# Will this change to a Trainium2 kernel pass its check?

The kernel runs 3 model parts in a row (sana, mpt1b, qwenmoe) on the 8 cores of one Trainium2 chip. It is written with Tile and Bass and kept as a source tree under src/, which a build step joins into one file. The check builds it, runs it in the instruction-level simulator with the race detector on, and compares the outputs with a reference. The source before the change passes.

## The change

~~~diff
--- a/src/common/ln_cols.py
+++ b/src/common/ln_cols.py
@@ -74,8 +74,8 @@
     nc.vector.tensor_scalar(square, mv[:, i, 1:2], EPS[0], None, ALU.add).then_inc(v, 1)
     nc.gpsimd.wait_ge(v, 2 * (s.tiles + i) + 2)
     inverse_root_on_pool(k, b[s.tag + "r"][:, i : i + 1], square).then_inc(k.sem("mid_p"), 1)
-def scale_weight(k, s, chunks, gain):
+def scale_weight(k, engine, chunks, gain):
     for j, w in enumerate(chunks):
         g = k.buf["cols"][:, gain + j : gain + j + 1]
-        k.nc.gpsimd.tensor_scalar(w, w, g, None, ALU.mult).then_inc(k.sem("mid_g"), 1)
+        engine.tensor_scalar(w, w, g, None, ALU.mult).then_inc(k.sem("mid_g"), 1)
 
--- a/src/mpt1b/ln_mid.py
+++ b/src/mpt1b/ln_mid.py
@@ -18,8 +18,7 @@
     b = k.buf
     ln_cols.turn(k, NORM, i, b["m.zs"], b["m.h2O"][:, i, :])
     gather_rows(k, b["m.h2T"][:, i].rearrange("p (r g) f -> p r (g f)", g=2), b["m.h2O"][:, i, :], arrival(k, "mh2", i))
-def scale_weight(k):
-    for j in range(4):
-        k.nc.gpsimd.wait_ge(filled(k, f"m.up{j}"), 16)
-        ln_cols.scale_weight(k, NORM, [k.buf[f"m.up{j}"][:, c, :] for c in range(4)], G_M + 4 * j)
+def scale_weight(k, j):
+    k.nc.vector.wait_ge(filled(k, f"m.up{j}"), 16)
+    ln_cols.scale_weight(k, k.nc.vector, [k.buf[f"m.up{j}"][:, c, :] for c in range(4)], G_M + 4 * j)
 
--- a/src/sana/up.py
+++ b/src/sana/up.py
@@ -7,7 +7,6 @@
 from src.common.stream import filled
 from src.sana.config import B_M, B_UP, BIAS, BLOCKS, BROW_PARTS, CHUNKS, COLS, F_UP, G_M, UP
 from src.sana.dense import product
-from src.sana.ln_mid import NORM
 from src.sana.plan import COL_PARTS, COL_RESTS
 def clear(k):
     k.nc.vector.memset(k.buf["hidR"][:], 0.0)
@@ -25,7 +24,7 @@
     nc.scalar.wait_ge(k.full[SIDE], BIAS + 1)
     nc.scalar.copy(b["bvec"][:], k.bank[SIDE][:, 0:COLS]).then_inc(k.free[SIDE], 1)
     nc.gpsimd.wait_ge(k.full[SIDE], BIAS + 1)
-    ln_cols.scale_weight(k, NORM, [w[:, c, :] for c in range(CHUNKS)], G_M)
+    ln_cols.scale_weight(k, nc.gpsimd, [w[:, c, :] for c in range(CHUNKS)], G_M)
 def step(k, t):
     nc, b, n = k.nc, k.buf, UP + t
     if t == 0:
--- a/src/schedule.py
+++ b/src/schedule.py
@@ -103,8 +103,7 @@
         else:
             alibi.load(k, t - 2)
         project.values(k, t)
-        if t == 0:
-            consts.turn_vectors(k, 1)
+    consts.turn_vectors(k, 1)
     up.prepare(k)
     k.nc.gpsimd.wait_ge(k.sem("door"), 16)
     project.query(k, 0)
@@ -171,7 +170,6 @@
     for i in range(1, 4):
         down.step(k, i)
 def mpt_attention(k):
-    m_ln_mid.scale_weight(k)
     m_ln_in.measure(k, 0)
     m_ln_in.normalize(k, 0)
     pe.warm(k, 24, 4)
@@ -184,13 +182,16 @@
         qkv.keys(k, i)
         if i:
             attend.score(k, i - 1)
+            m_ln_mid.scale_weight(k, i - 1)
         if i < 2:
             m_ln_in.turn(k, i + 1)
         qkv.values(k, i)
         qkv.turn(k, i)
         if i:
             attend.mix(k, i - 1)
+    m_ln_mid.scale_weight(k, 2)
     attend.score(k, 2)
+    m_ln_mid.scale_weight(k, 3)
     m_out.step(k, 0)
     q_rows.send_residual(k)
     attend.mix(k, 2)
~~~

## Review

The diff moves the four m_ln_mid.scale_weight steps to the vector engine, which still increments mid_g, and moves consts.turn_vectors(k, 1) behind its loop. Which lines of src/ wait on mid_g or increment it, and which lines name turn_vectors, scale_weight, mid_g or the m.up tiles?

~~~text
$ grep -rnE 'mid_g|turn_vectors|scale_weight|m\.up' src
src/mpt1b/ln_mid.py:21:def scale_weight(k):
src/mpt1b/ln_mid.py:23:        k.nc.gpsimd.wait_ge(filled(k, f"m.up{j}"), 16)
src/mpt1b/ln_mid.py:24:        ln_cols.scale_weight(k, NORM, [k.buf[f"m.up{j}"][:, c, :] for c in range(4)], G_M + 4 * j)
src/mpt1b/plan.py:69:    up = [(f"m.up{j}", narrow(2 + j), (4, MID), _chunks(w[512 * j : 512 * (j + 1), :]), free[j]) for j in range(4)]
src/mpt1b/up.py:11:        nc.tensor.wait_ge(k.sem("mid_g"), NORM.gains + CHUNKS)
src/mpt1b/up.py:13:    pairs = [(b["m.h2T"][:, i, c, :], b[f"m.up{c // 4}"][:, c % 4, 512 * g : 512 * (g + 1)]) for c in range(CHUNKS)]
src/sana/up.py:28:    ln_cols.scale_weight(k, NORM, [w[:, c, :] for c in range(CHUNKS)], G_M)
src/sana/up.py:32:        nc.tensor.wait_ge(k.sem("mid_g"), CHUNKS)
src/schedule.py:88:    consts.turn_vectors(k, 0)
src/schedule.py:107:            consts.turn_vectors(k, 1)
src/schedule.py:174:    m_ln_mid.scale_weight(k)
src/common/consts.py:63:def turn_vectors(k, part):
src/common/ln_cols.py:77:def scale_weight(k, s, chunks, gain):
src/common/ln_cols.py:80:        k.nc.gpsimd.tensor_scalar(w, w, g, None, ALU.mult).then_inc(k.sem("mid_g"), 1)
~~~

The grep showed mid_g incremented at ln_cols.py:80 and waited on at mpt1b/up.py:11 and sana/up.py:32, and turn_vectors called at schedule.py:88 and 107. From the schedule hunks: what order do the steps around lines 88 to 147 give, and what lies between the old and the new place of turn_vectors(k, 1)?

~~~text
$ cat -n src/schedule.py | sed -n '76,155p'
76	    stream.issue(k, loads[2:3])
77	    out.load(k)
78	    out.add_bias(k)
79	    stream.issue(k, loads[3:])
80	def sana_attention(k):
81	    acts.use(k, acts.LOG_EXP)
82	    state.clear(k)
83	    ln_mid.clear(k)
84	    up.clear(k)
85	    ln_in.measure(k, 0)
86	    consts.cast_tables(k)
87	    ln_in.normalize(k, 0)
88	    consts.turn_vectors(k, 0)
89	    ln_in.turn(k, 0)
90	    ln_in.measure(k, 1)
91	    consts.load_vectors(k, 1)
92	    dense.load_rows(k)
93	    pe.warm(k, 20, 1)
94	    for t in range(4):
95	        project.keys(k, t)
96	        if t < 3:
97	            ln_in.normalize(k, t + 1)
98	            ln_in.turn(k, t + 1)
99	        if t == 2:
100	            ln_mid.share_means(k)
101	        if t < 2:
102	            ln_in.measure(k, t + 2)
103	        else:
104	            alibi.load(k, t - 2)
105	        project.values(k, t)
106	        if t == 0:
107	            consts.turn_vectors(k, 1)
108	    up.prepare(k)
109	    k.nc.gpsimd.wait_ge(k.sem("door"), 16)
110	    project.query(k, 0)
111	    state.gather(k)
112	    project.query(k, 1)
113	    project.turn_query(k, 0)
114	    mix.attend(k, 0)
115	    project.query(k, 2)
116	    mix.turn(k, 0)
117	    project.turn_query(k, 1)
118	    mix.attend(k, 1)
119	    project.query(k, 3)
120	    mix.turn(k, 1)
121	    project.turn_query(k, 2)
122	    mix.attend(k, 2)
123	    project.turn_query(k, 3)
124	    mix.turn(k, 2)
125	    mix.attend(k, 3)
126	    mix.turn(k, 3)
127	    ln_mid.put_means(k)
128	    alibi.make(k)
129	def sana_mlp(k):
130	    acts.use(k, acts.GELU)
131	    keys.turn(k, 0)
132	    pe.warm(k, 10, 4)
133	    out.step(k, 0)
134	    m_ln_mid.share_means(k)
135	    out.step(k, 1)
136	    ln_mid.turn(k, 0)
137	    out.share(k, 0)
138	    out.step(k, 2)
139	    ln_mid.turn(k, 1)
140	    out.share(k, 1)
141	    out.step(k, 3)
142	    ln_mid.turn(k, 2)
143	    out.share(k, 2)
144	    keys.turn(k, 1)
145	    ln_mid.turn(k, 3)
146	    out.share(k, 3)
147	    ln_mid.root(k, 0)
148	    up.step(k, 0)
149	    m_ln_mid.put_means(k)
150	    keys.turn(k, 2)
151	    ln_mid.root(k, 1)
152	    up.step(k, 1)
153	    up.turn(k, 0)
154	    ln_mid.root(k, 2)
155	    keys.turn(k, 3)
~~~

The same grep placed the definition of turn_vectors at consts.py:63. Which engines, banks, semaphore counts and column tiles does turn_vectors use for parts 0 and 1, and who waits for its results in this file?

~~~text
$ cat -n src/common/consts.py | sed -n '1,80p'
1	import numpy as np
2	from src.common.arena import SIDE
3	from src.common.kit import BF, F32, P
4	from src.common.pe import flip
5	VECTORS = (
6	    (("sana_g_a", 0, 2240), ("sana_b_a", 18, 2240)),
7	    (("sana_g_m", 36, 0), ("sana_b_m", 54, 0), ("mpt1b_g_a", 72, 2048), ("mpt1b_g_m", 88, 2048), ("qwenmoe_g_a", 104, 2048)),
8	)
9	FIRST, ROWS, PARTS = (0, 36), (36, 84), (4, 11)
10	BUFFERS = {
11	    "ident": ("keep", 0, (P, P), BF),
12	    "ones": ("keep", 256, (P, P), BF),
13	    "cols": ("keep", 512, (P, 120), F32),
14	    "eps": ("keep", 992, (P, 4), F32),
15	    "vecs0": ("work", 30208, (ROWS[0], P), BF),
16	    "vecs1": ("work", 29952, (ROWS[1], P), BF),
17	    "smask": ("keep", 1120, (P, 132), BF),
18	    "delta": ("keep", 17504, (P, 16, 16), BF),
19	    "pick": ("keep", 18016, (P, 16), BF),
20	    "tables": ("work", 27808, (P, 532), F32),
21	}
22	EPS = (1e-5, 1e-6, -0.5)
23	def tables(k):
24	    heads, one = np.arange(P) // 32, np.eye(16)
25	    same = np.concatenate([heads[:, None] == heads[None, :], heads[:, None] == np.arange(4)[None, :]], axis=1)
26	    columns = [np.eye(P), same, np.tile(one.reshape(1, -1), (P, 1)), np.tile(one, (8, 1))]
27	    k.table["tables"] = k.nc.inline_tensor(np.concatenate(columns, axis=1).astype(np.float32), name="tables")
28	def fill(k):
29	    nc, b = k.nc, k.buf
30	    for part in range(2):
31	        last = nc.vector.memset(b[f"vecs{part}"][:], 0.0)
32	    last.then_inc(k.sem("const"), 1)
33	    nc.vector.memset(b["ones"][:], 1.0)
34	    for i, e in enumerate(EPS):
35	        last = nc.vector.memset(b["eps"][:, i : i + 1], e)
36	    last.then_inc(k.sem("const"), 1)
37	def load_vectors(k, part):
38	    nc, rows = k.nc, k.buf[f"vecs{part}"]
39	    nc.scalar.wait_ge(k.sem("const"), 1)
40	    for name, column, length in VECTORS[part]:
41	        row, whole, source = column - FIRST[part], length // P, k.ins[name]
42	        parts = [(rows[row : row + whole, :], source[0 : whole * P].rearrange("(k p) -> k p", p=P))]
43	        if not length:
44	            per = source.rearrange("(r f) -> r f", r=8)
45	            parts = [(rows[row + g : row + 16 : 2, :], per[:, P * g : P * (g + 1)]) for g in range(2)]
46	            for h, w in ((0, 16), (1, 8)):
47	                out = rows[row + 16 + h : row + 17 + h, :].rearrange("o (r p) -> o r p", r=8)[:, :, 0:w]
48	                parts.append((out, per[:, 256 + 16 * h : 256 + 16 * h + w].unsqueeze(0)))
49	        if length % P:
50	            parts.append((rows[row + whole : row + whole + 1, 0 : length % P], source[whole * P : length].unsqueeze(0)))
51	        for out, in_ in parts:
52	            nc.scalar.dma_start(out=out, in_=in_).then_inc(k.sem(f"vecs{part}"), 16)
53	def load_tables(k):
54	    k.nc.scalar.dma_start(out=k.buf["tables"][:], in_=k.table["tables"][:, :]).then_inc(k.sem("tables"), 16)
55	def cast_tables(k):
56	    nc, b = k.nc, k.buf
57	    nc.vector.wait_ge(k.sem("tables"), 16)
58	    at = 0
59	    for name, width in (("ident", P), ("smask", 132), ("delta", 256), ("pick", 16)):
60	        out = b[name][:].rearrange("p a c -> p (a c)") if name == "delta" else b[name][:]
61	        nc.vector.tensor_copy(out, b["tables"][:, at : at + width]).then_inc(k.sem("cast"), 1)
62	        at += width
63	def turn_vectors(k, part):
64	    nc, b = k.nc, k.buf
65	    nc.tensor.wait_ge(k.sem("cast"), 1)
66	    nc.tensor.wait_ge(k.sem(f"vecs{part}"), 16 * PARTS[part])
67	    bank, n = k.bank[SIDE][:].bitcast(BF), ROWS[part]
68	    if part:
69	        nc.tensor.wait_ge(k.free[SIDE], part)
70	    flip(nc, bank, [b[f"vecs{part}"][:, :]], b["ident"]).then_inc(k.full[SIDE], 1)
71	    nc.vector.wait_ge(k.full[SIDE], part + 1)
72	    out = b["cols"][:, FIRST[part] : FIRST[part] + n]
73	    nc.vector.tensor_copy(out, bank[:, 0:n]).then_inc(k.free[SIDE], 1)
~~~

The same grep placed a caller of scale_weight at sana/up.py:28 and a waiter on mid_g at line 32. Which tile, bank and gain columns does this block use in prepare, and what guards each of them on the tensor, scalar and pool engines?

~~~text
$ cat -n src/sana/up.py | sed -n '1,60p'
1	from src.common import ln_cols
2	from src.common.arena import SIDE
3	from src.common.exchange import arrival
4	from src.common.kit import ACT, ALU, P
5	from src.common.outbox import post, turn_out
6	from src.common.pe import chain
7	from src.common.stream import filled
8	from src.sana.config import B_M, B_UP, BIAS, BLOCKS, BROW_PARTS, CHUNKS, COLS, F_UP, G_M, UP
9	from src.sana.dense import product
10	from src.sana.ln_mid import NORM
11	from src.sana.plan import COL_PARTS, COL_RESTS
12	def clear(k):
13	    k.nc.vector.memset(k.buf["hidR"][:], 0.0)
14	def prepare(k):
15	    nc, b, w = k.nc, k.buf, k.buf["sana.wup"]
16	    nc.vector.tensor_copy(b["bcol"][:], b["cols"][:, B_M : B_M + CHUNKS]).then_inc(k.sem("bcol"), 1)
17	    nc.tensor.wait_ge(k.sem("bcol"), 1)
18	    nc.tensor.wait_ge(filled(k, "sana.wup"), 16 * COL_PARTS)
19	    nc.tensor.wait_ge(k.sem("rest.sana.wup"), 16 * COL_RESTS)
20	    nc.tensor.wait_ge(k.sem("brow"), 16 * BROW_PARTS)
21	    nc.tensor.wait_ge(k.free[SIDE], BIAS)
22	    pairs = [(b["bcol"][:, c : c + 1].to_broadcast([P, P]), w[:, c, :]) for c in range(CHUNKS)]
23	    pairs.append((b["ones"][0:1, :], b["brow"][0:1, B_UP : B_UP + COLS]))
24	    chain(nc, k.bank[SIDE][:, 0:COLS], pairs).then_inc(k.full[SIDE], 1)
25	    nc.scalar.wait_ge(k.full[SIDE], BIAS + 1)
26	    nc.scalar.copy(b["bvec"][:], k.bank[SIDE][:, 0:COLS]).then_inc(k.free[SIDE], 1)
27	    nc.gpsimd.wait_ge(k.full[SIDE], BIAS + 1)
28	    ln_cols.scale_weight(k, NORM, [w[:, c, :] for c in range(CHUNKS)], G_M)
29	def step(k, t):
30	    nc, b, n = k.nc, k.buf, UP + t
31	    if t == 0:
32	        nc.tensor.wait_ge(k.sem("mid_g"), CHUNKS)
33	    nc.tensor.wait_ge(arrival(k, "h2", t), 32)
34	    acc = product(k, n, t, "h2T", "sana.wup", COL_PARTS)
35	    ut = b["ut"][:, t % 2, :]
36	    nc.vector.wait_ge(k.sem("mid_p"), t + 1)
37	    if t >= 2:
38	        nc.vector.wait_ge(k.sem("up_h"), t - 1)
39	    nc.vector.wait_ge(k.full[n % 4], n // 4 + 1)
40	    nc.vector.scalar_tensor_tensor(ut, acc, b["midr"][:, t : t + 1], b["bvec"][:], ALU.mult, ALU.add).then_inc(k.free[n % 4], 1)
41	    if t >= 2:
42	        m = F_UP[t - 2]
43	        nc.scalar.wait_ge(k.full[4 + m % 3], m // 3 + 1)
44	    nc.scalar.wait_ge(k.free[n % 4], n // 4 + 1)
45	    nc.scalar.activation(b["hs"][:, t % 2, 0:COLS], ut, ACT.Gelu_apprx_tanh).then_inc(k.sem("up_h"), 1)
46	def turn(k, t):
47	    nc, b = k.nc, k.buf
48	    m = F_UP[t]
49	    nc.tensor.wait_ge(k.sem("up_h"), t + 1)
50	    bank = turn_out(k, m, b["hs"][:, t % 2, :], BLOCKS)
51	    nc.vector.wait_ge(k.full[4 + m % 3], m // 3 + 1)
52	    nc.vector.tensor_copy(b["hidO"][:, t, :], bank[:, 0:256])
53	    nc.vector.tensor_copy(b["hidR"][0:24, t, :], bank[0:24, 256:384]).then_inc(k.free[4 + m % 3], 1)
54	    nc.gpsimd.wait_ge(k.free[4 + m % 3], m // 3 + 1)
55	    post(k, b["hidT"], b["hidO"], b["hidR"], "hid", t)
56	def wait_input(k, engine):
57	    for t in range(4):
58	        engine.wait_ge(arrival(k, "h2", t), 32)
~~~

Turn_vectors waits for cast and vecs1, flips into bank SIDE and copies to cols[36:120] on vector (consts.py:65-73); vecs1 is 84 rows of 128 BF at work 29952. Nothing in up.py:14-28 places sana.wup. Which tiles of src/ lie in the work region near byte 29952, the region where a longer life of vecs1 could collide?

~~~text
$ grep -rnE '"work"|def work|work =' src
src/mpt1b/plan.py:28:    "mmidws": ("work", 34720, (P, CHUNKS), F32),
src/mpt1b/plan.py:29:    "mmidwm": ("work", 34784, (P, CHUNKS), F32),
src/mpt1b/plan.py:30:    "mmidwb": ("work", 34848, (P, CHUNKS), F32),
src/mpt1b/plan.py:31:    "mmidwg": ("work", 34912, (P, 8, CHUNKS), F32),
src/mpt1b/plan.py:32:    "mmidmean": ("work", 35456, (P, TILES), F32),
src/mpt1b/plan.py:36:    "m.qkT": ("work", 0, (P, 4, TILES * P), BF),
src/mpt1b/plan.py:37:    "m.v": ("work", 3072, (P, TILES, COLS), BF),
src/mpt1b/plan.py:38:    "m.s": ("work", 4608, (P, 2, 384), F32),
src/mpt1b/plan.py:39:    "m.p": ("work", 7680, (P, 2, 384), BF),
src/mpt1b/plan.py:40:    "m.pT": ("work", 9216, (P, 2, 384), BF),
src/mpt1b/plan.py:41:    "m.mixO": ("work", 10976, (P, TILES, COLS), BF),
src/mpt1b/plan.py:42:    "m.zs": ("work", 14048, (P, 2, COLS), BF),
src/mpt1b/plan.py:43:    "m.h2O": ("work", 15200, (P, TILES, COLS), BF),
src/mpt1b/plan.py:44:    "m.z": ("work", 24736, (P, 2, DIM), BF),
src/mpt1b/plan.py:45:    "m.gap": ("work", 24736, (P, 2, 384), F32),
src/mpt1b/plan.py:46:    "m.qk": ("work", 32928, (P, 2, 512), BF),
src/mpt1b/plan.py:53:    "m.ys": ("work", 12512, (P, TILES, COLS), BF),
src/mpt1b/plan.py:54:    "m.hid": ("work", 32928, (P, 2, 512), BF),
src/mpt1b/plan.py:55:    "m.hidT": ("work", 16736, (P, TILES, 8, P), BF),
src/mpt1b/plan.py:71:    places = (narrow(6), narrow(7), ("work", 24736), narrow(0))
src/qwenmoe/plan.py:17:    "q.rows": ("work", 8192, (TOKENS, 2048), BF),
src/qwenmoe/plan.py:23:    "q.s": ("work", 10240, (TOKENS, 4, 2, 64), F32),
src/qwenmoe/plan.py:24:    "q.rot": ("work", 8192, (TOKENS, 4, 2, 64), F32),
src/qwenmoe/plan.py:26:    "q.qm": ("work", 22880, (P, 2, TOKENS, TOKENS), BF),
src/qwenmoe/plan.py:42:    "q.pm": ("work", 0, (P, 4, TOKENS, TOKENS), BF),
src/qwenmoe/plan.py:43:    "q.mx": ("work", 2048, (TOKENS, COLS), BF),
src/qwenmoe/plan.py:44:    "q.mixO": ("work", 2560, (P, 32), BF),
src/qwenmoe/plan.py:45:    "q.ys": ("work", 3136, (TOKENS, COLS), BF),
src/qwenmoe/plan.py:46:    "q.y2": ("work", 3648, (TOKENS, 8, COLS), BF),
src/qwenmoe/plan.py:60:    places = {"q": (narrow(10), mpt.V[2]), "k": (narrow(11), mpt.OUT[2]), "v": (("work", 0), mpt.ATTEND[2] + 1)}
src/sana/plan.py:32:    "bvec": ("work", 30464, (P, COLS), F32),
src/sana/plan.py:33:    "ut": ("work", 31584, (P, 2, COLS), F32),
src/sana/plan.py:34:    "midwg": ("work", 33824, (P, 8, 19), F32),
src/sana/plan.py:35:    "midws": ("work", 34432, (P, 19), F32),
src/sana/plan.py:36:    "midwm": ("work", 34528, (P, 19), F32),
src/sana/plan.py:37:    "midwb": ("work", 34624, (P, 19), F32),
src/sana/plan.py:38:    "bcol": ("work", 35488, (P, CHUNKS), BF),
src/sana/plan.py:39:    "kt": ("work", 0, (P, TILES, HEAD_COLS), BF),
src/sana/plan.py:40:    "vt": ("work", 2304, (P, TILES, HEAD_COLS), BF),
src/sana/plan.py:41:    "qs": ("work", 4608, (P, 2, HEAD_COLS), BF),
(58 lines in all)
~~~

Turn_vectors uses bank SIDE with free count part and full count part + 1 (consts.py:69-73), and up.prepare reads cols on vector (up.py:16) before its tensor wait for free[SIDE] at BIAS (up.py:21). Which other lines of src/ use SIDE, BIAS or the cols tile, and with what counts?

~~~text
$ grep -rnE 'SIDE|BIAS|"cols"|vecs|"bcol"' src
src/mpt1b/down.py:1:from src.common.arena import SIDE
src/mpt1b/down.py:34:    total = k.bank[SIDE][:, 0:COLS]
src/mpt1b/down.py:36:    nc.tensor.wait_ge(k.free[SIDE], REDUCE + i)
src/mpt1b/down.py:37:    chain(nc, total, [(b["ident"][:, :], b["m.got"][:, i % 2, r, :]) for r in range(8)]).then_inc(k.full[SIDE], 1)
src/mpt1b/down.py:38:    nc.vector.wait_ge(k.full[SIDE], REDUCE + i + 1)
src/mpt1b/down.py:39:    nc.vector.tensor_tensor(b["m.ys"][:, i, :], total, b["m.x1"][:, i, :], op=ALU.add).then_inc(k.free[SIDE], 1)
src/mpt1b/down.py:40:    nc.gpsimd.wait_ge(k.free[SIDE], REDUCE + i + 1)
src/mpt1b/config.py:13:TURN, REDUCE, SIDE_END = 4, 7, 10
src/mpt1b/attend.py:1:from src.common.arena import SIDE
src/mpt1b/attend.py:9:    nc.tensor.wait_ge(k.free[SIDE], TURN + i + 1)
src/mpt1b/qkv.py:2:from src.common.arena import SIDE
src/mpt1b/qkv.py:16:        nc.scalar.wait_ge(k.full[SIDE], TURN + i - 1)
src/mpt1b/qkv.py:34:    nc.tensor.wait_ge(k.free[SIDE], TURN + i)
src/mpt1b/qkv.py:35:    bank = k.bank[SIDE][:].bitcast(BF)
src/mpt1b/qkv.py:36:    flip(nc, bank, [b["m.qk"][:, i % 2, P * g : P * (g + 1)] for g in range(4)], b["ident"]).then_inc(k.full[SIDE], 1)
src/mpt1b/qkv.py:37:    nc.vector.wait_ge(k.full[SIDE], TURN + i + 1)
src/mpt1b/qkv.py:39:    nc.vector.tensor_copy(out, bank[:, 0:512].rearrange("p (g f) -> p g f", g=4)).then_inc(k.free[SIDE], 1)
src/qwenmoe/config.py:13:BIAS_PARTS, ANGLE_PARTS = 3, 2
src/qwenmoe/project.py:1:from src.common.arena import SIDE
src/qwenmoe/project.py:6:from src.qwenmoe.config import ANGLE_PARTS, BIAS_PARTS, CHUNKS, COLS, QK, RMS, ROWS, TOKENS, V
src/qwenmoe/project.py:16:    k.nc.sync.wait_ge(k.free[SIDE], REDUCE + 1)
src/qwenmoe/project.py:28:    nc.vector.wait_ge(k.sem("q.bias"), 16 * BIAS_PARTS)
src/qwenmoe/rows.py:47:    gain = b["cols"][:, G_A : G_A + CHUNKS].unsqueeze(2).to_broadcast([P, CHUNKS, TOKENS])
src/sana/mix.py:1:from src.common.arena import SIDE
src/sana/mix.py:9:        nc.tensor.wait_ge(k.free[SIDE], STATE + 1)
src/sana/config.py:12:BIAS, STATE, SIDE_END = 2, 3, 4
src/sana/state.py:1:from src.common.arena import SIDE
src/sana/state.py:7:    nc, b, bank = k.nc, k.buf, k.bank[SIDE]
src/sana/state.py:10:    nc.tensor.wait_ge(k.free[SIDE], STATE)
src/sana/state.py:17:    last.then_inc(k.full[SIDE], 1)
src/sana/state.py:19:    nc.vector.wait_ge(k.full[SIDE], STATE + 1)
src/sana/state.py:24:    last.then_inc(k.free[SIDE], 1)
src/sana/plan.py:38:    "bcol": ("work", 35488, (P, CHUNKS), BF),
src/sana/ln_in.py:2:from src.common.arena import SIDE
src/sana/ln_in.py:19:            engine.wait_ge(k.free[SIDE], 1)
src/sana/up.py:2:from src.common.arena import SIDE
src/sana/up.py:8:from src.sana.config import B_M, B_UP, BIAS, BLOCKS, BROW_PARTS, CHUNKS, COLS, F_UP, G_M, UP
src/sana/up.py:16:    nc.vector.tensor_copy(b["bcol"][:], b["cols"][:, B_M : B_M + CHUNKS]).then_inc(k.sem("bcol"), 1)
src/sana/up.py:17:    nc.tensor.wait_ge(k.sem("bcol"), 1)
src/sana/up.py:21:    nc.tensor.wait_ge(k.free[SIDE], BIAS)
(66 lines in all)
~~~

In up.py:16 vector reads cols without a wait, and after the change its writer at consts.py:73 is the vector instruction before it unless another stands between. From consts.py:73 and up.py:16: what do the docs say on the ordering of dependent instructions of one engine and on the race detector?

~~~text
$ grep -rnE 'same engine|own engine|in order|program order|race detect|pipelin' docs
(library or docs, not printed)
~~~

The SIDE grep showed BIAS = 2 and no cols wait before up.py:16. The work grep printed 40 of its 58 lines, so the neighbours of vecs1 stay unseen in part, bvec at 30464 excepted. The docs grep pointed to 02-vector-engine.md lines 313 to 354 on write visibility and held instructions. Does that text order up.py:16 behind consts.py:73 without a wait?

~~~text
$ cat -n docs/trainium-docs/engines/02-vector-engine.md | sed -n '311,366p'
(library or docs, not printed)
~~~

It does not: for two consecutive vector ops that no semaphore separates, measured on trn2 with ordering left relaxed as by default, the page reports that a copy of the tail of a tile just written saw the writer's last columns stale. A semaphore, one vector op in between or the strict ordering setting each removed this, and in raw bass the semaphore has to be written by hand. From consts.py:73 and up.py:16: which code of lib/concourse decides whether the race detector orders two instructions of one engine?

~~~text
$ grep -rnE '(same.engine|same.queue|same_engine|intervening|program.order|in-order).*|class RaceDetector|def .*race' lib/concourse
(library or docs, not printed)
~~~

The grep showed no line on one engine's order; it pointed to the class RaceDetector at lib/concourse/race_detector.pyi:112, which may carry its rules. For consts.py:73 followed by up.py:16, what do the lines around that class say on an engine's own earlier instructions and on an instruction in between?

~~~text
$ cat -n lib/concourse/race_detector.pyi | sed -n '60,139p'
(library or docs, not printed)
~~~

Those lines of race_detector.pyi showed nothing on one engine's own order. The vector page and 04-gpsimd-engine.md:145 speak of an unwaited pair on one engine. For consts.py:73 before up.py:16: what do docs say the detector reports for a read behind a write of the same engine?

~~~text
$ grep -rnE '[Ss]ame-engine|unwaited|race detector (orders|reports|treats|counts|flags|assumes)' docs
(library or docs, not printed)
~~~

The docs say waits within one engine are often required (01-bass.md:203). For raw Bass on Pool, where an instruction reads partitions that a different Q7 core wrote in the Pool instruction just before, 04-gpsimd-engine.md:144-145 says that the simulator's detector reports the pair when no wait stands between. Still open: the byte range of vecs1 at 29952 and the vector wait for m.up. From mpt1b/plan.py:69 of the first grep: at which points are the m.up loads freed to start, so that the new vector waits could block?

~~~text
$ cat -n src/mpt1b/plan.py | sed -n '22,84p'
22	    "mlnmv": ("keep", 17184, (P, TILES, 2), F32),
23	    "mlntmp": ("keep", 17216, (P, TILES), F32),
24	    "mlnr": ("keep", 17248, (P, TILES), F32),
25	    "mmidmv": ("keep", 17280, (P, TILES, 2), F32),
26	    "mmidtmp": ("keep", 17312, (P, TILES), F32),
27	    "mmidr": ("keep", 17344, (P, TILES), F32),
28	    "mmidws": ("work", 34720, (P, CHUNKS), F32),
29	    "mmidwm": ("work", 34784, (P, CHUNKS), F32),
30	    "mmidwb": ("work", 34848, (P, CHUNKS), F32),
31	    "mmidwg": ("work", 34912, (P, 8, CHUNKS), F32),
32	    "mmidmean": ("work", 35456, (P, TILES), F32),
33	    "m.max": ("keep", 17376, (P, 6), F32),
34	    "m.sum": ("keep", 17408, (P, 6), F32),
35	    "m.inv": ("keep", 17440, (P, 6), F32),
36	    "m.qkT": ("work", 0, (P, 4, TILES * P), BF),
37	    "m.v": ("work", 3072, (P, TILES, COLS), BF),
38	    "m.s": ("work", 4608, (P, 2, 384), F32),
39	    "m.p": ("work", 7680, (P, 2, 384), BF),
40	    "m.pT": ("work", 9216, (P, 2, 384), BF),
41	    "m.mixO": ("work", 10976, (P, TILES, COLS), BF),
42	    "m.zs": ("work", 14048, (P, 2, COLS), BF),
43	    "m.h2O": ("work", 15200, (P, TILES, COLS), BF),
44	    "m.z": ("work", 24736, (P, 2, DIM), BF),
45	    "m.gap": ("work", 24736, (P, 2, 384), F32),
46	    "m.qk": ("work", 32928, (P, 2, 512), BF),
47	}
48	MLP_BUFFERS = {
49	    "m.part": ("b", 0, (P, TILES, DIM), BF),
50	    "m.got": ("ring", NARROW, (P, 2, 8, COLS), BF),
51	    "m.y1_0": ("a", 0, (P, 8, COLS), BF),
52	    "m.y1_1": ("a", 4096, (P, 8, COLS), BF),
53	    "m.ys": ("work", 12512, (P, TILES, COLS), BF),
54	    "m.hid": ("work", 32928, (P, 2, 512), BF),
55	    "m.hidT": ("work", 16736, (P, TILES, 8, P), BF),
56	    "m.y1_2": ("a", 8192, (P, 8, COLS), BF),
57	}
58	def _chunks(source):
59	    return lambda slot: [(slot[:, :, 0 : source.shape[1]], source.rearrange("(c p) n -> p c n", p=P))]
60	def _pieces(source, n):
61	    width = DIM // n
62	    rows = source.rearrange("(c p) n -> p c n", p=P)
63	    return lambda slot: [(slot[:, :, width * j : width * (j + 1)], rows[:, :, width * j : width * (j + 1)]) for j in range(n)]
64	def loads(k):
65	    i, square, more, w = k.ins, (CHUNKS, COLS), (CHUNKS, COLS + 2), k.ins["mpt1b_w_up"]
66	    places = {"v": (10, None), "q": (0, sana.KV + 6), "k": (1, sana.KV + 7), "o": (11, None)}
67	    first = [(f"m.w{n}", narrow(j), more if n == "o" else square, _chunks(i[f"mpt1b_w_{n}"][:, :]), after) for n, (j, after) in places.items()]
68	    free = (sana.QUERY + 3, sana.OUT + 3, sana.OUT + 3, sana.UP + 3)
69	    up = [(f"m.up{j}", narrow(2 + j), (4, MID), _chunks(w[512 * j : 512 * (j + 1), :]), free[j]) for j in range(4)]
70	    w = i["mpt1b_w_down"]
71	    places = (narrow(6), narrow(7), ("work", 24736), narrow(0))
72	    free = (sana.DOWN + 3, sana.DOWN + 3, V[1], QK[2])
73	    down = [(f"m.down{j}", places[j], (2, DIM), _pieces(w[COLS * j : COLS * (j + 1), :], DOWN_PARTS[j]), free[j]) for j in range(4)]
74	    return first, up, down
~~~

The m.up loads are released at sana.QUERY + 3, sana.OUT + 3 twice and sana.UP + 3 (mpt1b/plan.py:68-69), products with sana names, so the new vector waits likely do not block; their issue lines were not read. The looks left the neighbours of vecs1 open. Does the check report the unwaited pair at consts.py:73 and up.py:16?

## Verdict

1. The change moves turn_vectors(k, 1) behind the loop, directly before up.prepare, and moves the four m.up scalings to vector. 2. turn_vectors ends with the vector copy into cols[36:120] (consts.py:72-73). up.prepare begins with the vector copy of cols at B_M into bcol (up.py:16). No wait stands between them; the wait at consts.py:71 is ahead of the write, and tensor's wait for free[SIDE] at up.py:21 does not hold the vector copy. 3. Before, the write came in round t = 0 and rounds 1 to 3 of the loop lay between; their waits likely proved the write finished. Now the pair is adjacent on vector. 4. The vector page (line 325) says that the DRAIN after a vector op does not make a read-after-write on that engine safe, as measured on trn2 in the default relaxed ordering mode with consecutive ops and no semaphore, and leaves the semaphore to the author in raw bass; 01-bass.md:203 calls waits within one engine often required. The detector's own rule for vector was not read, so its report is likely, not proven. 5. mid_g: sana waits for CHUNKS (up.py:32) and mpt1b for NORM.gains + CHUNKS (mpt1b/up.py:11). Vector's increments come in mpt_attention, behind up.py:39 on vector, which needs the product that stands behind tensor's wait; this likely closes it. 6. m.up waits: loads are released at sana products (mpt1b/plan.py:68-69), so a block is unlikely, but their issue was not read. 7. The longer life of vecs1 at work 29952 to 30208 stays open, as its neighbours were not all printed. Step 4 weighs most: a data race on cols.

Forecast: data race.

## The check

~~~text
tile_stack_sana_mpt1b_qwenmoe.py: 42 modules, 1751 lines
E   concourse.bass_interp.WorkerRaceCondition: Worker process crashed during simulation: 1 (exit code 1), 2 (exit code 1), 3 (exit code 1), 4 (exit code 1), 5 (exit code 1), 6 (exit code 1), 7 (exit code 1), 8 (exit code 1)
E   Worker 1 raised bass_rust.RaceCondition: Single-core race (core 0)
E   READ(timed_kernel/cols_96) without proper synchronization with prior op WRITE(timed_kernel/cols_96) which is DVE instruction #89, but this READ is only synchronized with DVE instructions through #86.
E   Prior Instruction I-817 : DVE TensorCopy wait:S[full7]>=2 out=[dt.float32@timed_kernel/cols_96_set+36:[[120, 128], [1, 84]]] in=[dt.bfloat16@bank7_set:[[1024, 128], [1, 84]]]  update:S[free7]++1 layer=timed_kernel
E   Current Instruction I-818 : DVE TensorCopy out=[dt.bfloat16@timed_kernel/bcol_134_set:[[18, 128], [1, 18]]] in=[dt.float32@timed_kernel/cols_96_set+54:[[120, 128], [1, 18]]]  update:S[bcol]++1 layer=timed_kernel
E   Prior WRITE AP: PhysicalAccessPattern(ap=[[120, 128], [1, 84]], offset=36, dtype=dt.float32, dynamic_ap_info=None, memref='timed_kernel/cols_96', memsetref='timed_kernel/cols_96_set', shape_register=None, bass_ap=None)
E   Current READ AP: PhysicalAccessPattern(ap=[[120, 128], [1, 18]], offset=54, dtype=dt.float32, dynamic_ap_info=None, memref='timed_kernel/cols_96', memsetref='timed_kernel/cols_96_set', shape_register=None, bass_ap=None)
E   Shadow view of prior WRITE:441
E   Shadow view of current READ:442
E   Prior Instruction Traceback:
E     File "test_sim_stack_sana_mpt1b_qwenmoe.py", line 1161, in test_tile_stack_sana_mpt1b_qwenmoe
E       _rtest()
E     File "test_sim_stack_sana_mpt1b_qwenmoe.py", line 867, in test_tile_stack_sana_mpt1b_qwenmoe
E       _ret = tile_stack_sana_mpt1b_qwenmoe_kernel(tc, ins, outs)
E     File "src/main.py:8, in tile_stack_sana_mpt1b_qwenmoe_kernel
E       schedule__run(tc, ins, outs)
E     File "src/schedule.py:39, in schedule__run
E       schedule__sana_attention(k)
E     File "src/schedule.py:106, in schedule__sana_attention
E       common_consts__turn_vectors(k, 1)
E     File "src/common/consts.py:73, in common_consts__turn_vectors
E       nc.vector.tensor_copy(out, bank[:, 0:n]).then_inc(k.free[common_arena__SIDE], 1)
E   Current Instruction Traceback:
E     File "test_sim_stack_sana_mpt1b_qwenmoe.py", line 1161, in test_tile_stack_sana_mpt1b_qwenmoe
E       _rtest()
E     File "test_sim_stack_sana_mpt1b_qwenmoe.py", line 867, in test_tile_stack_sana_mpt1b_qwenmoe
E       _ret = tile_stack_sana_mpt1b_qwenmoe_kernel(tc, ins, outs)
E     File "src/main.py:8, in tile_stack_sana_mpt1b_qwenmoe_kernel
E       schedule__run(tc, ins, outs)
E     File "src/schedule.py:39, in schedule__run
E       schedule__sana_attention(k)
E     File "src/schedule.py:107, in schedule__sana_attention
E       sana_up__prepare(k)
E     File "src/sana/up.py:15, in sana_up__prepare
E       nc.vector.tensor_copy(b["bcol"][:], b["cols"][:, sana_config__B_M : sana_config__B_M + sana_config__CHUNKS]).then_inc(k.sem("bcol"), 1)
E   caused by RuntimeError: in instruction I-818: OpDebugInfo(OpDebugInfoData { op_name: None, tensorizer_id: None, filename: Some("tile_stack_sana_mpt1b_qwenmoe.py"), lineno: Some(1430), bass_funcname: Some("sana_up__prepare"), kernel_name: Some("test_tile_stack_sana_mpt1b_qwenmoe:timed_kernel"), 
E   (The other workers' errors are in this exception's `raised`, and on stderr.)
1 failed
~~~

## Finding the cause

The check confirmed the unwaited pair: the read at src/sana/up.py:15 of the new file follows the write at src/common/consts.py:73, synchronised through DVE instruction #86 and not #89. Left open was the longer life of vecs1 at work 29952 to 30208. From the work grep: which tiles of sana/plan.py lie in those bytes?

~~~text
$ cat -n src/sana/plan.py | sed -n '1,80p'
1	import concourse.bass as bass
2	from src.common.kit import BF, F32, P
3	from src.common.stream import wide
4	from src.sana.config import BROW, CHUNKS, COLS, DIM, HEAD_COLS, ONES, REPEATED, TILES
5	CORE = ("core_a", "core_b", "hbm")
6	SHARDS = {
7	    "sana_w_o": (None, CORE), "sana_b_o": (CORE,),
8	    "sana_w_mup": (None, CORE), "sana_b_mup": (CORE,), "sana_w_mdown": (None, CORE), "sana_b_mdown": (CORE,),
9	}
10	BUFFERS = {
11	    "x": ("c", 0, (P, TILES, DIM), BF),
12	    "h": ("a", 0, (P, TILES, CHUNKS, P), BF),
13	    "mixT": ("b", 0, (P, TILES, CHUNKS, P), BF),
14	    "h2T": ("a", 0, (P, TILES, CHUNKS, P), BF),
15	    "hidT": ("b", 0, (P, TILES, CHUNKS, P), BF),
16	    **{f"y0_{t}": ("c", 4480 * t, (P, 8, COLS), BF) for t in range(TILES)},
17	    "brow": ("keep", 1408, (1, BROW), BF),
18	    "bo": ("keep", 2560, (P, COLS), BF),
19	    "xres": ("keep", 4832, (P, TILES, COLS), BF),
20	    "x1": ("keep", 7072, (P, TILES, COLS), F32),
21	    "lnst": ("keep", 11552, (P, TILES, 5, 6), F32),
22	    "lnmv": ("keep", 12032, (P, TILES, 2), F32),
23	    "lntmp": ("keep", 12064, (P, TILES), F32),
24	    "lnr": ("keep", 12096, (P, TILES), F32),
25	    "midst": ("keep", 12128, (P, TILES, 1, 6), F32),
26	    "midgot": ("keep", 12224, (P, TILES, 8, 6), F32),
27	    "midmv": ("keep", 12992, (P, TILES, 2), F32),
28	    "midtmp": ("keep", 13024, (P, TILES), F32),
29	    "midr": ("keep", 13056, (P, TILES), F32),
30	    "midmean": ("keep", 1024, (P, TILES), F32),
31	    "mid0": ("keep", 1056, (P, TILES), F32),
32	    "bvec": ("work", 30464, (P, COLS), F32),
33	    "ut": ("work", 31584, (P, 2, COLS), F32),
34	    "midwg": ("work", 33824, (P, 8, 19), F32),
35	    "midws": ("work", 34432, (P, 19), F32),
36	    "midwm": ("work", 34528, (P, 19), F32),
37	    "midwb": ("work", 34624, (P, 19), F32),
38	    "bcol": ("work", 35488, (P, CHUNKS), BF),
39	    "kt": ("work", 0, (P, TILES, HEAD_COLS), BF),
40	    "vt": ("work", 2304, (P, TILES, HEAD_COLS), BF),
41	    "qs": ("work", 4608, (P, 2, HEAD_COLS), BF),
42	    "qT": ("work", 5760, (P, 3, TILES * P), BF),
43	    "saug": ("work", 8832, (P, 3, 132), BF),
44	    "den": ("work", 9632, (P, 2, 3, 4), F32),
45	    "rec": ("work", 9728, (P, 2, 3, 4), F32),
46	    "ms": ("work", 9824, (P, 2, HEAD_COLS), BF),
47	    "mixO": ("work", 10976, (P, TILES, 256), BF),
48	    "mixR": ("work", 13024, (32, TILES, P), BF),
49	    "zs": ("work", 14048, (P, 2, HEAD_COLS), BF),
50	    "h2O": ("work", 15200, (P, TILES, 256), BF),
51	    "h2R": ("work", 17248, (32, TILES, P), BF),
52	    "hs": ("work", 18272, (P, 2, HEAD_COLS), BF),
53	    "hidO": ("work", 19424, (P, TILES, 256), BF),
54	    "hidR": ("work", 21472, (32, TILES, P), BF),
55	    "ys": ("work", 22496, (P, TILES, COLS), BF),
56	}
57	def first_column(engine, core):
58	    first = core * HEAD_COLS - ((core + 1) >> 3) * REPEATED
59	    return engine.snap(first.with_bounds(min_val=0, max_val=DIM - HEAD_COLS))
60	def _heads(k, source, bias):
61	    def parts(slot):
62	        cols = bass.ds(k.head0, HEAD_COLS)
63	        rows = source[0:2176, cols].rearrange("(k p) c -> p k c", p=P)
64	        last = [(slot[0:ONES, 17, :], source[2176:DIM, cols]), (slot[ONES : ONES + 1, 17, :], bias[cols].unsqueeze(0))]
65	        return [(slot[:, 0:17, :], rows), *last]
66	    return parts
67	def clear_chunks(k):
68	    v, b = k.nc.vector, k.buf
69	    for name in ("sana.wk", "sana.wv", "sana.wq"):
70	        v.memset(b[name][ONES:P, 17, :], 0.0)
71	    v.memset(b["sana.wo"][0:REPEATED, 14, :], 0.0)
72	    for name in ("sana.wup", "sana.wdown"):
73	        v.memset(b[name][96:P, 17, :], 0.0)
74	    v.memset(b["h"][ONES:P, :, 17, :], 0.0).then_inc(k.sem("chunks"), 1)
75	    v.wait_ge(k.sem("chunks"), 1)
76	    v.memset(b["h"][ONES : ONES + 1, :, 17, :], 1.0).then_inc(k.sem("chunks"), 1)
77	def _by_core(source, rows):
78	    n = DIM // rows
79	    per = source[0 : rows * n].rearrange("(r f) c -> r f c", f=rows)
80	    def parts(slot):
~~~

The race message names free7 as the semaphore that consts.py:73 increments, and config.py:12 printed BIAS = 2. A wait on free[SIDE] in prepare is the candidate cure. Which lines of src/common increment or wait on free[SIDE] or full[SIDE], or use bank SIDE?

~~~text
$ grep -rnE 'SIDE\b|SIDE_END' src/common
src/common/arena.py:5:ACC, FLIP, SIDE = (0, 1, 2, 3), (4, 5, 6), 7
src/common/consts.py:2:from src.common.arena import SIDE
src/common/consts.py:67:    bank, n = k.bank[SIDE][:].bitcast(BF), ROWS[part]
src/common/consts.py:69:        nc.tensor.wait_ge(k.free[SIDE], part)
src/common/consts.py:70:    flip(nc, bank, [b[f"vecs{part}"][:, :]], b["ident"]).then_inc(k.full[SIDE], 1)
src/common/consts.py:71:    nc.vector.wait_ge(k.full[SIDE], part + 1)
src/common/consts.py:73:    nc.vector.tensor_copy(out, bank[:, 0:n]).then_inc(k.free[SIDE], 1)
src/common/pe.py:1:from src.common.arena import SIDE
src/common/pe.py:17:    k.nc.tensor.wait_ge(k.free[SIDE], uses)
src/common/pe.py:19:        k.nc.tensor.matmul(k.bank[SIDE][:, 0:128], k.buf["ident"][:], k.buf["ident"][:], start=True, stop=True)
~~~

Before this result came, the bytes of vecs1 and the counts of free[SIDE] stood open. The alibi steps at schedule.py:104 now run before turn_vectors(k, 1). Which tiles does the alibi code declare or load, and where in the arena do they lie?

~~~text
$ grep -rnE '"(keep|work|ring|a|b)", [0-9A-Z]+|dma_start' src/mpt1b/alibi.py
9:        k.nc.scalar.dma_start(out=k.buf["m.gap"][:], in_=k.table["gap"][:, :, :]).then_inc(k.sem("gap"), 16)
12:        k.nc.scalar.dma_start(out=k.buf["m.slope"][:], in_=slope).then_inc(k.sem("gap"), 16)
~~~

In sana/plan.py no tile touches 29952 to 30208 (ys starts at 22496, bvec at 30464), and alibi.py:9 loads m.gap, 24736 plus 2 x 384 x 4 bytes, ending at 27808. The earlier work grep was cut. Which lines of src/ place anything in work from 22000 upward?

~~~text
$ grep -rnE '"work", (2[2-9]|3[0-9])[0-9]{3}' src
src/mpt1b/plan.py:28:    "mmidws": ("work", 34720, (P, CHUNKS), F32),
src/mpt1b/plan.py:29:    "mmidwm": ("work", 34784, (P, CHUNKS), F32),
src/mpt1b/plan.py:30:    "mmidwb": ("work", 34848, (P, CHUNKS), F32),
src/mpt1b/plan.py:31:    "mmidwg": ("work", 34912, (P, 8, CHUNKS), F32),
src/mpt1b/plan.py:32:    "mmidmean": ("work", 35456, (P, TILES), F32),
src/mpt1b/plan.py:44:    "m.z": ("work", 24736, (P, 2, DIM), BF),
src/mpt1b/plan.py:45:    "m.gap": ("work", 24736, (P, 2, 384), F32),
src/mpt1b/plan.py:46:    "m.qk": ("work", 32928, (P, 2, 512), BF),
src/mpt1b/plan.py:54:    "m.hid": ("work", 32928, (P, 2, 512), BF),
src/mpt1b/plan.py:71:    places = (narrow(6), narrow(7), ("work", 24736), narrow(0))
src/qwenmoe/plan.py:26:    "q.qm": ("work", 22880, (P, 2, TOKENS, TOKENS), BF),
src/sana/plan.py:32:    "bvec": ("work", 30464, (P, COLS), F32),
src/sana/plan.py:33:    "ut": ("work", 31584, (P, 2, COLS), F32),
src/sana/plan.py:34:    "midwg": ("work", 33824, (P, 8, 19), F32),
src/sana/plan.py:35:    "midws": ("work", 34432, (P, 19), F32),
src/sana/plan.py:36:    "midwm": ("work", 34528, (P, 19), F32),
src/sana/plan.py:37:    "midwb": ("work", 34624, (P, 19), F32),
src/sana/plan.py:38:    "bcol": ("work", 35488, (P, CHUNKS), BF),
src/sana/plan.py:55:    "ys": ("work", 22496, (P, TILES, COLS), BF),
src/common/consts.py:15:    "vecs0": ("work", 30208, (ROWS[0], P), BF),
src/common/consts.py:16:    "vecs1": ("work", 29952, (ROWS[1], P), BF),
src/common/consts.py:20:    "tables": ("work", 27808, (P, 532), F32),
~~~

The grep shows no tile at 29952 to 30208 but vecs1 and the later m.z and m.down2, so its longer life is safe. Open is the new vector wait for m.up. From the schedule hunk: in which order are the m.up loads and the mpt steps issued around mpt_attention?

~~~text
$ cat -n src/schedule.py | sed -n '146,225p'
146	    ln_mid.root(k, 0)
147	    up.step(k, 0)
148	    m_ln_mid.put_means(k)
149	    keys.turn(k, 2)
150	    ln_mid.root(k, 1)
151	    up.step(k, 1)
152	    up.turn(k, 0)
153	    ln_mid.root(k, 2)
154	    keys.turn(k, 3)
155	    up.step(k, 2)
156	    up.turn(k, 1)
157	    ln_mid.root(k, 3)
158	    keys.turn(k, 4)
159	    up.turn(k, 2)
160	    pe.warm(k, 8, 4)
161	    up.step(k, 3)
162	    keys.turn(k, 5)
163	    up.turn(k, 3)
164	    acts.use(k, acts.LOG_EXP)
165	    pe.warm(k, 8, 4)
166	    down.step(k, 0)
167	    keys.turn(k, 6)
168	    pe.warm(k, 10, 4)
169	    keys.turn(k, 7)
170	    for i in range(1, 4):
171	        down.step(k, i)
172	def mpt_attention(k):
173	    m_ln_in.measure(k, 0)
174	    m_ln_in.normalize(k, 0)
175	    pe.warm(k, 24, 4)
176	    m_ln_in.turn(k, 0)
177	    pe.warm(k, 20, 4)
178	    for i in range(3):
179	        if i < 2:
180	            m_ln_in.measure(k, i + 1)
181	            m_ln_in.normalize(k, i + 1)
182	        qkv.keys(k, i)
183	        if i:
184	            attend.score(k, i - 1)
185	            m_ln_mid.scale_weight(k, i - 1)
186	        if i < 2:
187	            m_ln_in.turn(k, i + 1)
188	        qkv.values(k, i)
189	        qkv.turn(k, i)
190	        if i:
191	            attend.mix(k, i - 1)
192	    m_ln_mid.scale_weight(k, 2)
193	    attend.score(k, 2)
194	    m_ln_mid.scale_weight(k, 3)
195	    m_out.step(k, 0)
196	    q_rows.send_residual(k)
197	    attend.mix(k, 2)
198	    m_ln_mid.turn(k, 0)
199	    m_ln_mid.share(k, 0)
200	    m_out.step(k, 1)
201	    m_ln_mid.turn(k, 1)
202	    m_ln_mid.share(k, 1)
203	def mpt_mlp(k):
204	    acts.use(k, acts.GELU)
205	    m_ln_mid.root(k, 0)
206	    pe.warm(k, 8, 7)
207	    m_up.step(k, 0, 0)
208	    m_out.step(k, 2)
209	    m_ln_mid.turn(k, 2)
210	    m_ln_mid.share(k, 2)
211	    m_ln_mid.root(k, 1)
212	    m_up.step(k, 0, 1)
213	    m_up.turn(k, 0, 0)
214	    m_up.turn(k, 0, 1)
215	    m_ln_mid.root(k, 2)
216	    for c in range(4):
217	        m_down.step(k, 0, c)
218	    m_down.wait_parts(k, 0)
219	    q_rows.send_parts(k)
220	    q_project.load(k)
221	    m_up.step(k, 1, 0)
222	    m_up.step(k, 1, 1)
223	    m_up.turn(k, 1, 0)
224	    q_rows.add_up(k)
225	    q_rows.wait_parts(k, k.nc.gpsimd)
~~~

Beside the schedule order, the queue on which the m.up loads start decides whether a vector wait can block. From filled, imported from src/common/stream.py: how are the loads issued, on which engine, and with which waits?

~~~text
$ grep -rnE . src/common/stream.py
1:from src.common.arena import start_of
2:from src.common.kit import BF, P
3:WIDE, NARROW = 10_368, 8_192
4:TAIL = 12 * NARROW + 64
5:def wide(j):
6:    return ("ring", WIDE * j)
7:def narrow(j):
8:    return ("ring", NARROW * j)
9:def place_loads(k, loads):
10:    for name, (region, offset), shape, _, _ in loads:
11:        k.buf[name] = k.nc.alloc_sbuf_tensor_at(name, [P, *shape], BF, offset=start_of(region) + offset)
12:def filled(k, name):
13:    return k.sem(f"filled.{name}")
14:def issue(k, loads):
15:    sp = k.nc.sync
16:    for name, _, _, parts, after in loads:
17:        if after is not None:
18:            sp.wait_ge(k.full[after % 4], after // 4 + 1)
19:        for slot_part, source in parts(k.buf[name]):
20:            sp.dma_start(out=slot_part, in_=source).then_inc(filled(k, name), 16)
~~~

The start of the schedule decides in which order the loads are listed for that queue. From schedule.py:76-79 of the earlier read: in which order do the lines before them issue the first, m.up and m.down loads?

~~~text
$ cat -n src/schedule.py | sed -n '22,80p'
22	SENDS = (2 + 4 * 8) + (2 + 3 * 5) + 4
23	def store_rows(k, out, t, name):
24	    k.nc.sync.dma_start(out=k.outs[out][t * P : (t + 1) * P, :], in_=name.rearrange("p r c -> p (r c)"))
25	def run(tc, ins, outs):
26	    with ExitStack() as stack:
27	        k = Kit(tc, ins, outs)
28	        open_arena(stack, k)
29	        consts.tables(k)
30	        alibi.table(k)
31	        for buffers in (consts.BUFFERS, plan.BUFFERS, m_plan.BUFFERS, m_plan.MLP_BUFFERS, q_plan.EARLY_BUFFERS, q_plan.BUFFERS):
32	            place(k, buffers)
33	        first = plan.loads(k)
34	        m_first, m_ups, m_downs = m_plan.loads(k)
35	        q_keys, q_first, q_last = q_plan.loads(k)
36	        stream.place_loads(k, [*first, *m_first, *q_keys, *m_ups, *m_downs, *q_first, *q_last])
37	        with section(k, "rows"):
38	            sana_loads(k, [*first, *q_keys, *m_first])
39	            sana_attention(k)
40	            sana_mlp(k)
41	            for i in range(3):
42	                m_ln_in.keep_residual(k, i)
43	            stream.issue(k, [*m_ups, *m_downs])
44	            mpt_attention(k)
45	            mpt_mlp(k)
46	            q_rows.wait_parts(k, k.nc.sync)
47	            stream.issue(k, q_first)
48	        for t in range(4):
49	            store_rows(k, 0, t, k.buf[f"y0_{t}"])
50	        with section(k, "tokens"):
51	            qwen_attention(k, q_last)
52	        for i in range(2):
53	            store_rows(k, 1, i, k.buf[f"m.y1_{i}"])
54	        with section(k, "decode"):
55	            last_rows(k)
56	        store_rows(k, 1, 2, k.buf["m.y1_2"])
57	        k.nc.sync.dma_start(out=outs[2][:, :], in_=k.buf["q.y2"][:].rearrange("t r c -> t (r c)"))
58	def sana_loads(k, loads):
59	    exchange.open_doors(k)
60	    consts.fill(k)
61	    plan.clear_chunks(k)
62	    ln_in.load(k, 0, k.nc.scalar)
63	    consts.load_tables(k)
64	    consts.load_vectors(k, 0)
65	    k.core = k.nc.sync.partition_id()
66	    k.head0 = plan.first_column(k.nc.sync, k.core)
67	    k.nc.sync.wait_ge(k.sem("chunks"), 2)
68	    stream.issue(k, loads[0:1])
69	    ln_in.load(k, 1, k.nc.sync)
70	    stream.issue(k, loads[1:2])
71	    k.nc.gpsimd.wait_ge(k.sem("chunks"), 2)
72	    k.nc.gpsimd.wait_ge(stream.filled(k, "sana.wv"), 16 * plan.HEAD_PARTS)
73	    plan.load_rests(k)
74	    for t in (2, 3):
75	        ln_in.load(k, t, k.nc.sync)
76	    stream.issue(k, loads[2:3])
77	    out.load(k)
78	    out.add_bias(k)
79	    stream.issue(k, loads[3:])
80	def sana_attention(k):
~~~

The m.up loads are issued on sync before the m.down loads (schedule.py:43) and wait for full counts of sana products (stream.py:18), so the vector waits find them coming. The remaining fault is the pair on cols. Does a vector wait for free[SIDE] at BIAS before the bcol copy make the check pass?

The message names vector instruction I-818, the bcol copy at src/sana/up.py:15, which reads cols from column 54 (18 columns) while I-817, the copy at src/common/consts.py:73 into cols from column 36 (84 columns), is not known to be finished: the read is synchronised through DVE instruction #86, the write is #89. The hunk in src/schedule.py put turn_vectors(k, 1) at line 106, directly before up.prepare at line 107. Nothing waits between them on vector; before, rounds 1 to 3 of the loop lay between. The write increments free[SIDE], named free7. Part 0 brings it to 1 and part 1 to 2, which is BIAS in src/sana/config.py:12. Its next increment, at the bvec copy in up.py, comes only after the bias chain, which waits for bcol.

~~~diff
--- a/src/sana/up.py
+++ b/src/sana/up.py
@@ -12,6 +12,7 @@
     k.nc.vector.memset(k.buf["hidR"][:], 0.0)
 def prepare(k):
     nc, b, w = k.nc, k.buf, k.buf["sana.wup"]
+    nc.vector.wait_ge(k.free[SIDE], BIAS)
     nc.vector.tensor_copy(b["bcol"][:], b["cols"][:, B_M : B_M + CHUNKS]).then_inc(k.sem("bcol"), 1)
     nc.tensor.wait_ge(k.sem("bcol"), 1)
     nc.tensor.wait_ge(filled(k, "sana.wup"), 16 * COL_PARTS)
~~~

The check likely passes. The vector wait for free[SIDE] at 2 orders the bcol copy behind the cols write, and no other increment can reach 2 first. The late place of turn_vectors(k, 1) and the vector scaling of m.up stay as changed.

~~~text
tile_stack_sana_mpt1b_qwenmoe.py: 42 modules, 1752 lines
Relative error of output 0 in the simulator: 2.815e-03
Relative error of output 1 in the simulator: 4.233e-03
Relative error of output 2 in the simulator: 5.200e-03
1 passed
~~~

## Why

The change moved turn_vectors(k, 1) in src/schedule.py from round t = 0 of the loop to just before up.prepare. The call ends with the vector copy at src/common/consts.py:73, which writes columns 36 to 119 of cols; up.prepare begins with the vector copy into bcol, which reads columns 54 to 71. No wait stood between them, and the check raised RaceCondition: the write was DVE instruction #89, the read was synchronised only through #86. With one added line, a vector wait for free[SIDE] at BIAS, the count that the write brings about, the check passed. The runs do not isolate what ordered the pair before the change. Here the bcol copy's read of cols failed directly behind the write on its own engine, and held with rounds 1 to 3 or a wait on the write's increment between them.

Read before the verdict: src/schedule.py:76-155, src/common/consts.py:1-80, src/sana/up.py:1-60, docs/trainium-docs/engines/02-vector-engine.md:311-366, lib/concourse/race_detector.pyi:60-139, src/mpt1b/plan.py:22-84.
